# Will this change to a Trainium2 kernel pass its check?

The kernel runs 3 model parts in a row (llama1b, internvit, internlm) on the 8 cores of one Trainium2 chip. It is written with Tile and Bass and kept as a source tree under src/, which a build step joins into one file. The check builds it, runs it in the instruction-level simulator with the race detector on, and compares the outputs with a reference. The source before the change passes.

## The change

~~~diff
--- a/src/orders.py
+++ b/src/orders.py
@@ -7,6 +7,6 @@
 LAYER2 = "r5 Q0 R3 / Q1"
 LAYER2B = """
     [ S0 D0 S1 v0 D1 c40 M0 c41 T0 S2 D2 M1 c42 T1 S3 D3 V0 M2 c43 T2 S4 D4 V1 X0 M3 c44 T3 V2 X1 W0 M4 V3 c45 T4 X2 W1 X3 c46 V4 W2
-    W3 X4 c47 W4 Y0 Y1 e0 r8 r9 N0 r12 P0 c52 c53 U0 c54 c55 ] G0 b1 U1 U2 Z0 y0 U3 Y2 b2 G1 / z0"""
+    W3 X4 c47 W4 Y0 Y1 r8 e0 N0 r9 r12 P0 c52 c53 U0 c54 c55 ] G0 b1 U1 U2 Z0 y0 U3 Y2 b2 G1 / z0"""
 LAST = "G2 G3 G4 K0 K1 K2 Z1 b3 K3 Z2 b4 J0 J1 O0 b5 O1 b6"
 
--- a/src/steps.py
+++ b/src/steps.py
@@ -51,16 +51,16 @@
     elif step == "A0":
         more(e, held, 1, e.at["o2", "got"])
     elif step == "B0":
-        more(e, held, 1, e.at["h0", "got"])
+        more(e, held, 2, e.at["h0", "got"])
         middle.load(e, pid, 1)
     elif step == "B1":
         more(e, held, len(held), e.at["h1", "got"])
     elif step == "W5":
         attention.send(e, 3)
-        e.pool.wait(e.stream.mark["w_up", 2])
+        e.pool.wait(e.stream.mark["w_gate", 4])
         attention.send(e, 4)
         attention.send(e, 5)
-        more(e, held, 4, e.at["o5", "got"])
+        more(e, held, 3, e.at["o5", "got"])
         through = [lane.last() for lane in (e.pe, e.act, e.dve, e.pool)]
         e.stream.join(12, *through)
         e.stream.join(13, *through)
~~~

## Review

The change alters the order string LAYER2B in src/orders.py and two steps, B0 and W5, of src/steps.py. This read asks what the steps B0, B1 and W5 do around the changed lines, and what the function more does with its count.

~~~text
$ cat -n src/steps.py | sed -n '1,80p'
1	from src.common import consts, rank0, vectors, warm
2	from src.internlm import down as lm_down
3	from src.internlm import fold as lm_fold
4	from src.internlm import front as lm_front
5	from src.internlm import tail as lm_tail
6	from src.internlm import up as lm_up
7	from src.internvit import attention as iv_attention
8	from src.internvit import down as iv_down
9	from src.internvit import fold as iv_fold
10	from src.internvit import front as iv_front
11	from src.internvit import middle as iv_middle
12	from src.internvit import project as iv_project
13	from src.internvit import tail as iv_tail
14	from src.internvit import up as iv_up
15	from src.llama import attention, early, front, hidden, middle, rotary, tail
16	EARLY = {
17	    "N": early.norm, "P": early.spread, "F": front.columns, "f": front.factors, "Q": front.project, "q": front.queries, "y": front.queries_first, "z": front.queries_last, "k": front.keys_values, "R": rotary.products,
18	    "h": rotary.sums, "H": rotary.heads, "S": attention.scores, "D": attention.maxima, "J": attention.maxima_first, "K": attention.maxima_last,
19	    "M": attention.max_rows, "T": attention.weights, "t": attention.mask, "V": attention.values, "X": attention.columns, "W": attention.output,
20	    "A": middle.residual, "C": middle.factors, "E": middle.scale, "B": middle.spread, "G": lambda e, j: hidden.run(e, 0, j), "I": lambda e, j: hidden.run(e, 1, j),
21	    "g": lambda e, j: hidden.gate(e, 0, j), "u": lambda e, j: hidden.up(e, 0, j), "p": lambda e, j: hidden.multiply(e, 0, j), "w": warm.keep,
22	    "a": lambda e, j: hidden.part(e, 0, j, "gate", range(8)), "b": lambda e, j: hidden.part(e, 0, j, "gate", range(8, 16)),
23	    "c": lambda e, j: hidden.part(e, 0, j, "up", range(8)), "d": lambda e, j: hidden.part(e, 0, j, "up", range(8, 16)), "s": lm_fold.run,
24	}
25	LATE = {
26	    "L": tail.left, "a": tail.sum_left, "n": iv_front.norm, "p": iv_front.spread, "R": lambda e, i: (tail.right(e, 2 * i), tail.right(e, 2 * i + 1)), "r": tail.right, "c": tail.right_piece, "Y": tail.sum_right,
27	    "Q": iv_project.run, "v": iv_project.value_rows, "S": iv_attention.scores, "D": iv_attention.maxima, "M": iv_attention.max_rows,
28	    "T": iv_attention.weights, "V": iv_attention.values, "X": iv_attention.columns, "W": iv_attention.output,
29	    "e": iv_middle.early, "N": iv_middle.norm, "P": iv_middle.spread, "U": iv_up.run, "G": iv_down.run, "Z": iv_tail.run,
30	    "b": rank0.part, "w": warm.keep, "s": lm_fold.run, "y": lm_front.norm, "z": lm_front.spread, "K": lm_up.run, "J": lm_down.run, "O": lm_tail.run,
31	}
32	EXP, LN_EXP, GELU = "exp_and_others", "natural_log_exp_and_others", "gelu_apprx_tanh_and_others"
33	def more(e, held, n, *marks):
34	    e.sp.wait(*marks)
35	    e.stream.want(*held[:n])
36	    del held[:n]
37	def after_early(e, step, pid, held):
38	    if step == "k0":
39	        consts.picker(e)
40	    elif step == "F2":
41	        rotary.load(e, 3, 6, e.nc.sync)
42	        vectors.load_biases(e)
43	        vectors.load_gains(e, [n for n in vectors.GAINS if n != "llama1b_g_a"], e.nc.sync)
44	        more(e, held, 1, e.at["hE", "got"])
45	        middle.load(e, pid, 0)
46	        more(e, held, 2)
47	    elif step == "Q2":
48	        consts.bias_rows(e)
49	    elif step == "W0":
50	        vectors.turn_biases(e)
51	    elif step == "A0":
52	        more(e, held, 1, e.at["o2", "got"])
53	    elif step == "B0":
54	        more(e, held, 1, e.at["h0", "got"])
55	        middle.load(e, pid, 1)
56	    elif step == "B1":
57	        more(e, held, len(held), e.at["h1", "got"])
58	    elif step == "W5":
59	        attention.send(e, 3)
60	        e.pool.wait(e.stream.mark["w_up", 2])
61	        attention.send(e, 4)
62	        attention.send(e, 5)
63	        more(e, held, 4, e.at["o5", "got"])
64	        through = [lane.last() for lane in (e.pe, e.act, e.dve, e.pool)]
65	        e.stream.join(12, *through)
66	        e.stream.join(13, *through)
67	    elif step == "I0":
68	        tail.clear(e)
69	        iv_fold.load(e, 0, [e.at["columns", 1]])
70	    elif step == "I3":
71	        iv_fold.run(e, 0)
72	        iv_fold.load(e, 1, [e.at["fold", 0]])
73	    elif step == "s1":
74	        iv_fold.run(e, 1)
75	    elif step == "s3":
76	        lm_fold.release(e, 0)
77	    elif step == "I7":
78	        e.at["hTB free"] = e.pe.last()
79	        e.nc.scalar.preload_act_table_set(LN_EXP)
80	SENDS = {
~~~

Nothing has been shown yet of the order strings beyond the diff. This read asks how src/orders.py lists the steps of each layer and where r8, e0, N0, r9 and r12 stand in them.

~~~text
$ cat -n src/orders.py | sed -n '1,40p'
1	ATTENTION1 = """
2	    F0 N0 w5 y0 w2 P0 f0 z0 F1 k0 R0 f1 Q1 h0 H0 F2 R1 f2 S0 h1 Q2 D0 H1 R2 M0 S1 D1 T0 t0 Q3 h2 H2 M1 V0 R3 S2 X0 h3 D2 T1 t1 Q4 M2
3	    V1 H3 R4 W0 X1 T2 t2 h4 W1 V2 S3 X2 H4 D3 W2 S4 D4 q5 M3 k5 R5 T3 t3 h5 A0 H5 M4 C0 V3 E0 T4 B0 t4 X3 S5 D5 V4 W3 M5 X4 T5 t5
4	    W4 V5 a0 X5 c0 W5 b0 d0 p0 G1"""
5	HIDDEN = "g2 g3 u2 p2 u3 p3 A1 C1 E1 g4 B1 g5 u4 p4 u5 p5 g6 g7 u6 p6 u7 p7 I0 I1 I2 I3 I4 s0 I5 s1 I6 s2 s3 I7"
6	HAND_OVER = "L1 s4 L2 s5 L3 s6 L4 s7 L5 a0 n0 R0 p0 r2 a1 n1 r3 r4 p1 b0"
7	LAYER2 = "r5 Q0 R3 / Q1"
8	LAYER2B = """
9	    [ S0 D0 S1 v0 D1 c40 M0 c41 T0 S2 D2 M1 c42 T1 S3 D3 V0 M2 c43 T2 S4 D4 V1 X0 M3 c44 T3 V2 X1 W0 M4 V3 c45 T4 X2 W1 X3 c46 V4 W2
10	    W3 X4 c47 W4 Y0 Y1 e0 r8 r9 N0 r12 P0 c52 c53 U0 c54 c55 ] G0 b1 U1 U2 Z0 y0 U3 Y2 b2 G1 / z0"""
11	LAST = "G2 G3 G4 K0 K1 K2 Z1 b3 K3 Z2 b4 J0 J1 O0 b5 O1 b6"
~~~

This listing asks which files src/ holds, so that the streams, marks and pools can be followed.

~~~text
$ wc -l src/*
    1 src/NAME
  206 src/build.py
   15 src/common/arena.py
   27 src/common/banks.py
   17 src/common/config.py
   40 src/common/consts.py
   22 src/common/env.py
   22 src/common/exchange.py
   30 src/common/lanes.py
   25 src/common/matmul.py
   34 src/common/mix.py
    8 src/common/names.py
   43 src/common/norm.py
   95 src/common/places.py
   59 src/common/rank0.py
   35 src/common/rows.py
   35 src/common/sections.py
   11 src/common/shards.py
   70 src/common/softmax.py
   46 src/common/stream.py
   24 src/common/turn.py
   34 src/common/vectors.py
   13 src/common/warm.py
    2 src/internlm/config.py
   29 src/internlm/down.py
   23 src/internlm/fold.py
   24 src/internlm/front.py
   10 src/internlm/plan.py
   14 src/internlm/tail.py
   16 src/internlm/up.py
   21 src/internvit/attention.py
    5 src/internvit/config.py
   18 src/internvit/down.py
   28 src/internvit/fold.py
   20 src/internvit/front.py
   27 src/internvit/middle.py
    9 src/internvit/plan.py
   53 src/internvit/project.py
   16 src/internvit/spread.py
   14 src/internvit/tail.py
   35 src/internvit/up.py
   35 src/llama/attention.py
    4 src/llama/config.py
   32 src/llama/early.py
   65 src/llama/front.py
   26 src/llama/hidden.py
   60 src/llama/middle.py
   17 src/llama/plan.py
   35 src/llama/rotary.py
   69 src/llama/tail.py
    6 src/main.py
   11 src/orders.py
   49 src/schedule.py
  119 src/steps.py
 1804 total
~~~

Lines 33 to 36 of src/steps.py show that more waits on sp and then wants the first n held streams. This read asks what stream.want, mark and join do.

~~~text
$ cat -n src/common/stream.py | sed -n '1,46p'
1	SHARING = 26
2	class Stream:
3	    def __init__(self, e, tensors, now):
4	        self.e, self.tensors, self.gates = e, tensors, {}
5	        self.queue, self.free, self.slot_of, self.mark, self.n = [], [(s, ()) for s in range(now)], {}, {}, 0
6	        self.touched = set()
7	    def want(self, *loads):
8	        self.queue += loads
9	        self.feed()
10	    def feed(self):
11	        e = self.e
12	        while self.queue and self.free:
13	            key, parts = self.queue.pop(0)
14	            s, marks = self.free.pop(0)
15	            self.n += 1
16	            e.sp.wait(*marks)
17	            if self.n > SHARING or s not in self.gates:
18	                self.gates[s] = e.gate(f"load{self.n:02d}", [self.tensors[s]])
19	            gate = self.gates[s]
20	            how = {} if key[0] == "x" or key in ("w_q", "w_kv", "w_o") else dict(max_dma_last_dim=2048)
21	            for i, (out, src) in enumerate(parts(self.tensors[s])):
22	                if i and key == "w_q":
23	                    gate = e.gate(f"load{self.n:02d}b", [self.tensors[s]])
24	                e.nc.sync.dma_start(out=out, in_=src, **how).then_inc(gate.sem, 16)
25	                self.mark[key] = self.mark[key, i] = gate.raise_by(16)
26	            self.slot_of[key] = s
27	            self.touched.add(s)
28	    def tensor(self, key):
29	        self.touched.add(self.slot_of[key])
30	        return self.tensors[self.slot_of[key]]
31	    def release(self, key, *marks):
32	        self.free.append((self.slot_of[key], marks))
33	        self.feed()
34	    def join(self, slot, *marks):
35	        self.free.append((slot, marks))
36	        self.feed()
37	def view(slot, shape, at=0):
38	    n = 1
39	    for s in shape:
40	        n *= s
41	    names = "abcd"[: len(shape)]
42	    return slot[:, at : at + n].rearrange(f"p ({' '.join(names)}) -> p {' '.join(names)}", **dict(zip(names, shape)))
43	def features(w, k):
44	    return w.rearrange("(p k) n -> p k n", k=k)
45	def blocks(w):
46	    return w.rearrange("(k p) n -> p k n", p=128)
~~~

The held list comes to more from outside lines 33 to 66. This read asks how src/schedule.py builds held and runs the orders.

~~~text
$ cat -n src/schedule.py | sed -n '1,49p'
1	from concourse import mybir
2	from src import orders, steps
3	from src.common import consts, rank0, vectors, warm
4	from src.common.env import Env
5	from src.common.names import BF
6	from src.common.sections import section
7	from src.internlm import plan as lm_plan
8	from src.internvit import plan as iv_plan
9	from src.llama import early, plan, rotary
10	def start(e):
11	    loads = [*plan.loads(e.ins), *iv_plan.loads(e.ins), *lm_plan.loads(e.ins)]
12	    e.stream.want(loads[0])
13	    vectors.load_gains(e, ["llama1b_g_a"], e.nc.scalar)
14	    rotary.load(e, 0, 3, e.nc.scalar)
15	    early.load(e)
16	    warm.start(e, 12)
17	    e.nc.scalar.preload_act_table_set(steps.EXP)
18	    consts.fill(e)
19	    consts.fixed(e)
20	    e.sp.wait(e.at["queued"])
21	    e.stream.want(*loads[1 : plan.FIRST])
22	    return loads[plan.FIRST :]
23	def in_flight(*parts):
24	    return [way + part for way in ("got_", "sent_") for part in parts]
25	def run(tc, ins, outs):
26	    e = Env(tc, ins, outs)
27	    nc = tc.nc
28	    e.y = rank0.buffers(nc, BF)
29	    queues = {mybir.EngineType.SP, mybir.EngineType.Activation}
30	    with tc.manual_schedule(engines=queues):
31	        with section(e, "main", ["load31", "load32", "load33", *in_flight("r0", "r2")]):
32	            held = start(e)
33	            pid = nc.sync.partition_id()
34	            steps.run_early(e, orders.ATTENTION1 + " " + orders.HIDDEN, pid, held)
35	            steps.run_late(e, orders.HAND_OVER)
36	            steps.run_late(e, orders.LAYER2)
37	        rank0.store(e, nc.sync, pid, "y0a")
38	        with section(e, "layer2", in_flight("y0c", "h4", "x4")):
39	            steps.run_late(e, orders.LAYER2B)
40	        rank0.store(e, nc.sync, pid, "y0b")
41	        with section(e, "last", [f"got_{p}" for p in ("y1a", "y1b", "y2a", "y2b")], e.pool):
42	            e.dve.mark(nc.vector.memset(e.arena.small2[:, 60:61], 0.0))
43	            steps.run_late(e, orders.LAST)
44	            e.sp.wait(e.at["m3", "got"])
45	        rank0.store(e, nc.sync, pid, "y0c")
46	        rank0.store(e, nc.sync, pid, "y1a")
47	        rank0.store(e, nc.sync, pid, "y1b")
48	        for side in range(2):
49	            rank0.store_side(e, nc.sync, pid, side)
~~~

The first 80 lines of src/steps.py stop at SENDS. This read asks what the remaining lines do after each late step.

~~~text
$ cat -n src/steps.py | sed -n '80,119p'
80	SENDS = {
81	    "L2": lambda e: tail.send_left(e, 0), "L4": lambda e: tail.send_left(e, 1), "L5": lambda e: tail.send_left(e, 2),
82	    "b0": lambda e: tail.send_right(e, 0, 2), "r7": lambda e: tail.send_right(e, 2, 4), "r9": lambda e: tail.send_right(e, 4, 5),
83	    **{f"W{u}": lambda e, u=u: iv_attention.send(e, u, u + 1) for u in range(5)},
84	    "G0": lambda e: (iv_down.send(e, 0, 1), tail.send_right(e, 5, 7)), "G2": lambda e: iv_down.send(e, 1, 3), "G4": lambda e: iv_down.send(e, 3, 5),
85	}
86	TABLES = {"N0": GELU}
87	def after_late(e, step):
88	    halves = {"R": f"r{2 * int(step[1:]) + 1}"}.get(step[0], step)
89	    if halves in SENDS:
90	        SENDS[halves](e)
91	    if step in TABLES:
92	        e.nc.scalar.preload_act_table_set(TABLES[step])
93	    if step == "N0":
94	        e.exchange.credit("part2 free", [e.arena.h3Tb[:]], [e.at[o, "sent"] for o in ("o20", "o21", "o22", "o23", "o24")])
95	    if step == "L2":
96	        iv_front.ones(e)
97	        iv_fold.biases(e)
98	    elif step == "p1":
99	        lm_fold.release(e, 1, e.at["h21", "got"])
100	    elif step == "Q1":
101	        e.stream.release("w2_qkv", e.at["qkv2", 1])
102	    elif step == "c55":
103	        e.exchange.credit("hid free", [t[:] for t in (e.arena.h4T, e.arena.recv4a, e.arena.recv4b, e.arena.y4)], [e.at["down"]])
104	    elif step == "b2":
105	        lm_down.residual(e)
106	def run_early(e, order, pid, held):
107	    for step in order.split():
108	        EARLY[step[0]](e, int(step[1]))
109	        after_early(e, step, pid, held)
110	def run_late(e, order):
111	    for step in order.split():
112	        if step == "/":
113	            e.leave()
114	            continue
115	        if step in "[]":
116	            e.kept = e.banks.keep(1 if step == "[" else 0)
117	            continue
118	        LATE[step[0]](e, int(step[1:]))
119	        after_late(e, step)
~~~

The listing names src/common/places.py. This read asks where the stream tiles and the other tiles are placed in memory.

~~~text
$ cat -n src/common/places.py | sed -n '1,80p'
1	from math import prod
2	from src.common.names import BF, F32
3	SLOT, SLOTS = 8192, 12
4	NOW = 10
5	TOP = SLOT * SLOTS
6	LATE = (TOP + 96448, TOP + 104640)
7	PLAN = {
8	    "hE": (SLOT * NOW, [128, 8, 768], BF),
9	    "ident": (TOP, [128, 128], BF),
10	    "mask": (TOP + 256, [128, 128], BF),
11	    "pick": (TOP + 512, [128, 208], BF),
12	    "cols": (TOP + 928, [128, 8], F32),
13	    "gains": (TOP + 960, [128, 80], BF),
14	    "z": (TOP + 1312, [128, 2, 4, 65], BF),
15	    "small": (TOP + 2368, [128, 48], F32),
16	    "eps": (TOP + 2560, [128, 1], F32),
17	    "small2": (TOP + 112832, [128, 64], F32),
18	    "biased": (TOP + 113088, [128, 128], BF),
19	    "bias49": (TOP + 113344, [128, 32], BF),
20	    "half": (TOP + 113408, [128, 1], F32),
21	    "x1": (TOP + 2592, [128, 2048], F32),
22	    "own0": (TOP + 10784, [128, 2048], BF),
23	    "own1": (TOP + 86560, [128, 2048], BF),
24	    "y0": (TOP + 10784, [128, 2048], BF),
25	    "xn": (TOP + 14880, [128, 1024], BF),
26	    "junk": (TOP + 14880, [128, 2048], BF),
27	    "xn2": (TOP + 14880, [128, 1024], BF),
28	    "brow": (TOP + 16928, [33, 1024], BF),
29	    "hs": (TOP + 18976, [128, 2, 16, 48], BF),
30	    "vecrows": (TOP + 18976, [128, 128], BF),
31	    "hs2a": (TOP + 18976, [128, 8, 32], BF),
32	    "hs2b": (TOP + 19488, [128, 8, 48], BF),
33	    "hs3a": (TOP + 20256, [128, 8, 16], BF),
34	    "hs3b": (TOP + 20512, [128, 8, 64], BF),
35	    "hs4": (TOP + 21536, [128, 8, 16], BF),
36	    "blank": (TOP + 22048, [128, 512], BF),
37	    "hTA": (TOP + 22048, [128, 8, 768], BF),
38	    "silu": (TOP + 34336, [128, 2, 384], F32),
39	    "pT": (TOP + 37408, [128, 2, 6, 4, 128], BF),
40	    "xE": (TOP + 49696, [128, 2048], BF),
41	    "xnE": (TOP + 53792, [128, 2048], BF),
42	    "hsE": (TOP + 57888, [128, 48, 16], BF),
43	    "part": (TOP + 49696, [128, 3, 2048], BF),
44	    "recvA": (TOP + 61984, [128, 3, 2048], BF),
45	    "recvB": (TOP + 74272, [128, 3, 2048], BF),
46	    "xT": (TOP + 86560, [128, 2, 16, 128], BF),
47	    "qkT": (TOP + 94752, [128, 5, 768], BF),
48	    "v": (TOP + 102432, [128, 6, 1, 65], BF),
49	    "qk": (TOP + 103232, [128, 2, 5, 64], F32),
50	    "rot_a": (TOP + 105792, [128, 5, 64], F32),
51	    "rot_b": (TOP + 107072, [128, 5, 64], F32),
52	    "turned": (TOP + 108352, [128, 2, 5, 64], BF),
53	    "trig": (TOP + 109632, [128, 3, 6, 32], BF),
54	    "mix": (TOP + 110784, [128, 2, 4, 64], BF),
55	    "mixT": (TOP + 111808, [128, 2, 2, 128], BF),
56	    "hTB": (TOP + 37408, [128, 8, 768], BF),
57	    "hid": (TOP + 49696, [128, 8, 768], BF),
58	    "partL": (TOP + 61984, [128, 5, 1024], BF),
59	    "recvL": (TOP + 72224, [128, 5, 1024], BF),
60	    "recvR": (TOP + 22048, [128, 7, 1024], BF),
61	    "flat": (TOP + 91680, [128, 1024], BF),
62	    "h2Ta": (TOP + 36384, [128, 8, 256], BF),
63	    "h2Tb": (TOP + 40480, [128, 8, 384], BF),
64	    "v2": (TOP + 46624, [128, 5, 2, 65], BF),
65	    "v2T": (TOP + 47936, [128, 640], BF),
66	    "mix2": (TOP + 47936, [128, 2, 2, 64], BF),
67	    "mix2T": (TOP + 48448, [128, 2, 1, 128], BF),
68	    "q2T": (TOP + 82464, [128, 2, 640], BF),
69	    "k2T": (TOP + 85024, [128, 2, 640], BF),
70	    "p2T": (TOP + 66080, [128, 2, 5, 2, 128], BF),
71	    "part2": (TOP + 36384, [128, 5, 1024], BF),
72	    "recv2": (TOP + 72224, [128, 5, 1024], BF),
73	    "wo2": (TOP + 87584, [128, 1024], BF),
74	    "partR": (TOP + 89632, [128, 2, 1024], BF),
75	    "x1b": (TOP + 87584, [128, 1024], F32),
76	    "h3Ta": (TOP + 93728, [128, 8, 128], BF),
77	    "h3Tb": (TOP + 36384, [128, 8, 512], BF),
78	    "hid2": (TOP + 82464, [128, 4, 640], BF),
79	    "recvM": (TOP + 46624, [128, 1, 1024], BF),
80	    "partM": (TOP + 61984, [128, 5, 1024], BF),
~~~

The steps B0 and B1 spread through middle, and B0 also calls middle.load. This read asks what middle.load and middle.spread do in src/llama/middle.py.

~~~text
$ cat -n src/llama/middle.py | sed -n '1,60p'
1	from concourse import bass
2	from src.common import rows, vectors
3	from src.common.names import AF, AXIS, OP
4	from src.common.norm import EPS, inv_rms, over_rms
5	from src.common.turn import scaled, turn
6	from src.llama.config import WIDTH
7	def own(e, half):
8	    return e.arena.own1 if half else e.arena.own0
9	def load(e, pid, half):
10	    nc, dst = e.nc, own(e, half)
11	    gate = e.gate(f"own{half}", [dst])
12	    if half:
13	        e.sp.wait(e.at["qkv", 2])
14	    for c in range(2):
15	        for s in range(4):
16	            r, t = 64 * c + 16 * s, 3 * half + min(s, 2)
17	            x = e.ins["llama1b_x"][bass.ds(pid * 16 + 128 * t, 16), :]
18	            nc.sync.dma_start(out=dst[r : r + 16, 0 : WIDTH - 8 * c], in_=x[:, 8 * c : WIDTH]).then_inc(gate.sem, 16)
19	            e.at["own", half] = gate.raise_by(16)
20	def residual(e, half):
21	    nc, a, act, dve = e.nc, e.arena, e.act, e.dve
22	    recv, x1, sq = a.recvB if half else a.recvA, rows.half_of(a.x1, half), a.small[:, 40:44]
23	    x = own(e, half)[:].rearrange("r (p m) -> r p m", m=16)
24	    e.pe.wait(e.at["pick"])
25	    dve.wait(e.at["own", half], e.at["pick"])
26	    banks, ps = [e.banks.next(e.pe) for _ in range(2)], [slice(64 * j, 64 * j + 64) for j in range(2)]
27	    pieces = lambda j: [(64 * c + 16 * s, rows.folded(recv[:, s, :])[:, ps[j], c, :], e.at[f"o{3 * half + s}", "got"]) for s in range(3) for c in range(2)]
28	    marks = rows.gather(e, *((b, pieces(j)) for j, b in enumerate(banks)))
29	    pairs = lambda t: t.rearrange("r (p k) -> r p k", k=8)
30	    for j, b in enumerate(banks):
31	        cols = slice(512 * j, 512 * j + 512)
32	        dve.wait(marks[j])
33	        b.free = dve.mark(nc.vector.tensor_tensor(out=pairs(x1[:, cols]), in0=pairs(b.f), in1=x[:, ps[j], 0:8], op=OP.add))
34	        act.wait(b.free)
35	        e.at["squared1", half] = act.mark(nc.scalar.activation(out=a.junk[:, cols], in_=x1[:, cols], func=AF.Square, scale=WIDTH**-0.5, accum_out=sq[:, j : j + 1]))
36	def factors(e, half):
37	    nc, a, dve = e.nc, e.arena, e.dve
38	    sq = a.small[:, 40:44]
39	    dve.wait(e.at["squared1", half])
40	    for lo in (0, 64):
41	        swapped = dve.mark(nc.vector.tensor_scalar(out=sq[lo : lo + 64, 2:4], in0=sq[lo ^ 64 : (lo ^ 64) + 64, 0:2], scalar1=EPS / 2, scalar2=None, op0=OP.add))
42	    dve.wait(swapped)
43	    total = dve.mark(nc.vector.tensor_reduce(out=a.small[:, 44:45], in_=sq, axis=AXIS.X, op=OP.add))
44	    e.at["rs1", half] = inv_rms(e, a.small[:, 45:46], a.small[:, 44:45], total, eps=0)
45	def scale(e, half):
46	    a = e.arena
47	    e.at["normed1", half] = over_rms(e, rows.half_of(a.x1, half), a.xn, a.small[:, 45:46], slice(0, 128), 512, e.at["rs1", half], [e.at.get(("columns", half - 1))])
48	def spread(e, half):
49	    a, pe, dve = e.arena, e.pe, e.dve
50	    g, dst, b = vectors.gain(e, "llama1b_g_m"), a.hTB if half else a.hTA, e.banks.next(e.pe)
51	    x = a.xn[:].rearrange("r (p k) -> r k p", k=8)
52	    pe.wait(*e.at["normed1", half])
53	    e.at["columns", half] = turn(e, b, [x[:, k, :] for k in range(8)])
54	    dve.wait(e.at["llama1b_g_m"], e.at["columns", half])
55	    turned = b.b[:].rearrange("p (k c n) -> p c k n", k=8, c=2)
56	    loaded = [e.stream.mark["w_gate", 6]] if half else []
57	    for c, name in enumerate((f"h{half}a", f"h{half}")):
58	        ks = slice(8 * c, 8 * c + 8)
59	        b.free, last = scaled(e, a.hs[:, half, ks, :], turned[:, c, :, 0:48], g[:, ks])
60	        e.exchange.send(name, dst[:, :, 384 * c : 384 * c + 384], a.hs[:, half, ks, :].rearrange("p k n -> p (k n)"), [dst, a.hs], [last, *loaded], repeat="R p f -> S p R f")
~~~

src/common/stream.py lines 10 to 36 pair each load with the first free slot and wait on sp for its release marks. This read asks the order of the Llama loads and the value of FIRST.

~~~text
$ cat -n src/llama/plan.py | sed -n '1,17p'
1	from src.common.stream import blocks, features, view
2	FIRST = 5
3	def loads(ins):
4	    w = lambda name: ins["llama1b_w_" + name]
5	    x = lambda t: (("x", t), lambda s: [(s[:, 0:2048], ins["llama1b_x"][128 * t : 128 * t + 128, :])])
6	    out = [
7	        x(0),
8	        ("w_q", lambda s: [(view(s, [16, 256])[:, 8 * i : 8 * i + 8], features(w("q")[:, :], 16)[:, 8 * i : 8 * i + 8]) for i in range(2)]),
9	        x(1),
10	        ("w_kv", lambda s: [(view(s, [16, 64], 1024 * i), features(w(c)[:, :], 16)) for i, c in enumerate("kv")]),
11	        x(2),
12	        ("w_o", lambda s: [(view(s, [2, 2048]), blocks(w("o")[:, :]))]),
13	    ]
14	    for c, j in (("gate", 0), ("gate", 2), ("up", 0), ("up", 2), ("gate", 4), ("up", 4), ("gate", 6), ("up", 6)):
15	        out.append((("w_" + c, j), lambda s, c=c, j=j: [(view(s, [16, 256]), features(w(c)[:, 128 * j : 128 * j + 256], 16))]))
16	    down = lambda s, q: [(view(s, [8, 512]), blocks(w("down")[:, 512 * q : 512 * q + 512]))]
17	    return out + [(("w_down", q), lambda s, q=q: down(s, q)) for q in range(4)]
~~~

The sends of middle.spread go through e.exchange. This read asks what waits, credits and queues exchange.send uses in src/common/exchange.py.

~~~text
$ cat -n src/common/exchange.py | sed -n '1,22p'
1	from src.common.names import ALL
2	class Exchange:
3	    def __init__(self, e):
4	        self.e, self.first, self.sent = e, True, []
5	    def send(self, name, out, src, tensors, after, repeat=None, rearrange=None, **sizes):
6	        e = self.e
7	        got, sent = e.gate("got_" + name, tensors[:1]), e.gate("sent_" + name, tensors[1:])
8	        e.pool.wait(*after, *self.sent[:-3])
9	        extra = dict(bir_kernel_barrier=ALL) if self.first else {}
10	        self.first = False
11	        kind = dict(repeat=repeat) if repeat else dict(rearrange=rearrange)
12	        e.nc.gpsimd.remote_dma_broadcast_einops(out, src, remote_sem=got.sem, local_sem=sent.sem, sizes=sizes or None, **kind, **extra)
13	        e.at[name, "got"] = got.raise_by(16)
14	        e.at[name, "sent"] = sent.raise_by(e.nc.gpsimd.remote_dma_broadcast_local_sem_inc)
15	        self.sent.append(e.at[name, "sent"])
16	    def credit(self, name, buffers, after):
17	        e = self.e
18	        gate, said = e.gate("credit_" + name, []), e.gate("said_" + name, [])
19	        e.pool.wait(*after)
20	        word = e.nc.gpsimd.remote_sem_update_broadcast(gate.sem, said.sem, replica_group_size=8, release=buffers)
21	        e.at[name] = gate.raise_by(word.ins.remote_sem_inc())
22	        e.at[name, "sent"] = said.raise_by(word.ins.local_sem_inc())
~~~

Line 17 of src/steps.py maps F and f to the functions columns and factors of src/llama/front.py. This read asks in which steps slots return to the free list and with which marks.

~~~text
$ cat -n src/llama/front.py | sed -n '1,65p'
1	from src.common import vectors
2	from src.common.stream import view
3	from src.common.names import AF
4	from src.common.norm import inv_rms
5	from src.common.turn import scaled, turn
6	from src.llama import early
7	from src.llama.config import DIRECT, TILES, WIDTH
8	def factors(e, t):
9	    nc, a, act = e.nc, e.arena, e.act
10	    x, ss = e.stream.tensor(("x", t))[:, 0:WIDTH], a.small[:, t : t + 1]
11	    act.wait(e.stream.mark["x", t])
12	    e.at["squared", t] = act.mark(nc.scalar.activation(out=a.junk[:], in_=x, func=AF.Square, scale=WIDTH**-0.5, accum_out=ss))
13	    e.at["rs", t] = inv_rms(e, a.small[:, 8 + t : 9 + t], ss, e.at["squared", t])
14	    release(e, t)
15	def release(e, t):
16	    if ("squared", t) in e.at and ("x turned", t) in e.at:
17	        e.stream.release(("x", t), e.at["x turned", t], e.at["squared", t])
18	def columns(e, t):
19	    a, pe, dve = e.arena, e.pe, e.dve
20	    x, loaded = e.stream.tensor(("x", t))[:, 0:WIDTH], e.stream.mark["x", t]
21	    block, g = x.rearrange("p (f k) -> p k f", k=16), vectors.gain(e, "llama1b_g_a")
22	    for h in range(2):
23	        b = e.banks.next(pe)
24	        pe.wait(loaded, e.at["ident"])
25	        turned = turn(e, b, [block[:, 8 * h + k, :] for k in range(8)])
26	        dve.wait(turned, e.at["llama1b_g_a"], e.at.get(("qkv", t - 2)))
27	        out, ks = a.xT[:, t % 2, 8 * h : 8 * h + 8, :], slice(8 * h, 8 * h + 8)
28	        b.free, e.at["xT", t, h] = scaled(e, out, b.b[:].rearrange("p (k n) -> p k n", n=128), g[:, ks])
29	    e.at["x turned", t] = turned
30	    release(e, t)
31	def project(e, t):
32	    queries(e, t)
33	    keys_values(e, t)
34	def tokens(e, t, k):
35	    if t < DIRECT:
36	        return e.arena.xT[:, t % 2, k, :], e.at["xT", t, k // 8]
37	    return early.turned(e, t, k), e.at["hE", "got"]
38	def queries(e, t, part=slice(0, 16)):
39	    pe, wq = e.pe, view(e.stream.tensor("w_q"), [16, 256])
40	    if part.start == 0:
41	        e.at["q", t] = e.banks.next(pe)
42	    for k in range(16)[part]:
43	        x, ready = tokens(e, t, k)
44	        pe.wait(ready, e.stream.mark["w_q", k // 8])
45	        e.nc.tensor.matmul(out=e.at["q", t].f[:, 0:256], lhsT=x, rhs=wq[:, k, :], start=k == 0, stop=k == 15)
46	def queries_first(e, t):
47	    queries(e, t, slice(0, 8))
48	def queries_last(e, t):
49	    queries(e, t, slice(8, 16))
50	def keys_values(e, t):
51	    nc, a, pe, act = e.nc, e.arena, e.pe, e.act
52	    b, wkv = e.at["q", t], view(e.stream.tensor("w_kv"), [2, 16, 64])
53	    pe.wait(e.stream.mark["w_kv"])
54	    for k in range(16):
55	        ins = nc.tensor.matmul(out=b.f[:, 256:384], lhsT=tokens(e, t, k)[0], rhs=wkv[:, :, k, :], start=k == 0, stop=k == 15)
56	    e.at["qkv", t] = pe.mark(ins)
57	    if t == TILES - 1:
58	        e.stream.release("w_q", e.at["qkv", t])
59	        e.stream.release("w_kv", e.at["qkv", t])
60	        for slot in (10, 11):
61	            e.stream.join(slot, e.at["qkv", t])
62	    act.wait(e.at["qkv", t], e.at.get(("rs", t)), e.at.get(("turned", t - 2)))
63	    rs = a.small[:, 8 + t : 9 + t] if t < DIRECT else 1.0
64	    e.at["qk", t] = act.mark(nc.scalar.activation(out=a.qk[:, t % 2], in_=b.f[:, 0:320], func=AF.Copy, scale=rs))
65	    b.free = e.at["v", t] = act.mark(nc.scalar.activation(out=a.v[:, t, 0, 0:64], in_=b.f[:, 320:384], func=AF.Copy, scale=rs))
~~~

Lines 20 to 23 of src/steps.py map the gate and up steps to src/llama/hidden.py. This read asks when each gate and up slot is released.

~~~text
$ cat -n src/llama/hidden.py | sed -n '1,26p'
1	from src.common.stream import view
2	from src.common.matmul import chain, product
3	def part(e, half, j, c, ks=range(16)):
4	    hT, at, key, n = e.arena.hTB if half else e.arena.hTA, (j % 2) * 128, ("w_" + c, j - j % 2), 8 * half + j
5	    w = view(e.stream.tensor(key), [16, 256])
6	    b = e.banks.next(e.pe) if ks[0] == 0 else e.at["hidden", c, n][0]
7	    e.pe.wait(e.stream.mark[key])
8	    got = lambda k: e.at[f"h{half}" if k > 7 else f"h{half}a", "got"]
9	    pairs = [(w[:, k, at : at + 128], hT[:, :, 48 * k : 48 * k + 48], got(k)) for k in ks]
10	    e.at["hidden", c, n] = b, chain(e, b.f[:, 0:384], pairs, start=ks[0] == 0, stop=ks[-1] == 15)
11	    if half and j % 2:
12	        e.stream.release(key, e.at["hidden", c, n][1])
13	def gate(e, half, j):
14	    part(e, half, j, "gate")
15	def up(e, half, j):
16	    part(e, half, j, "up")
17	def multiply(e, half, j):
18	    a, n, at = e.arena, 8 * half + j, 1536 * j + 768 * half
19	    out = a.hid[:, j, 384 * half : 384 * half + 384].rearrange("p (t r i) -> p r t i", r=8, i=16)
20	    view4 = lambda x: x.rearrange("p (r t i) -> p r t i", r=8, i=16)
21	    sent = [e.at[f"o{3 + s}", "sent"] for s in range(at // 4096, (at + 767) // 4096 + 1)]
22	    e.at["product", n] = product(e, e.at["hidden", "gate", n], e.at["hidden", "up", n], a.silu[:, n % 2], out, view4, [e.at.get(("product", n - 2))], sent)
23	def run(e, half, j):
24	    gate(e, half, j)
25	    up(e, half, j)
26	    multiply(e, half, j)
~~~

The stream lines give w_gate 4 the same slot 0 as before: the releases of front.py queue 0 after the ten initial slots, and the pool wait is on its mark. The question left for the check is whether the earlier w_gate 4 load, the moved pool wait and the new order of N0 and r9 keep every access ordered.

## Verdict

1. The change loads w_gate 4 at B0 instead of W5, moves the pool wait before send o4 to that load, and puts r8 before e0 and N0 before r9.
2. Slots: stream.py pairs loads and free slots in order. Ten slots are free at first; x0 takes 0 and its release in front.py line 17 queues 0 behind 9. B0 gives w_up 2 slot 9 and w_gate 4 slot 0 after the x0 marks. W5 wants one fewer, so later pairs are unchanged.
3. Semaphore: slot 0 reuses the gate of x0 (SHARING 26). The second increment follows x0's readers. The next one needs the release in half 1 (hidden.py line 12), which needs h1, sent by pool after W5's wait.
4. Deadlock: the load waits on sp for h0 got, and pool sends h0 in B0 before W5. No cycle was found.
5. Pool: the part2 free credit now precedes send r4, yet waits for the five o2 sends itself; the order of sends is unchanged. The weightiest risk, the shared gate, comes out ordered.

Forecast: passes.

## The check

~~~text
tile_stack_llama1b_internvit_internlm.py: 52 modules, 1651 lines
Relative error of output 0 in the simulator: 4.125e-03
Relative error of output 1 in the simulator: 5.474e-03
Relative error of output 2 in the simulator: 6.657e-03
1 passed
~~~

## What the pass rests on

The check passed. src/steps.py line 94 guards part2 before remote h31 copies land in h3Tb. This grep asks where the library defines the update with release=.

~~~text
$ grep -rnE 'release=|release:|def remote_sem_update_broadcast' lib/concourse
(library or docs, not printed)
~~~

The grep pointed to lib/concourse/bass_core_rust.pyi lines 263 to 341 and to lib/concourse/tile.py from line 1224 on, which were not read; it did not show what release= orders. The question for this run is whether the credit may leave each core before its own o2 sends have finished reading part2, now that it stands ahead of send r4.

The pool wait for o20 to o24 sent in src/steps.py line 94 lets the part2 free credit leave a core after its sends have read part2. The change moves that credit ahead of send r4, so neither r4 nor its waits stand before it. Every core's sends h31a and h31 wait for the credit and write h3Tb, which starts with part2 at TOP+36384. Without the wait a remote copy can overwrite rows that an unfinished o2 send still reads, which the race detector should report as a race between part2 and h3Tb.

~~~diff
--- a/src/steps.py
+++ b/src/steps.py
@@ -91,7 +91,7 @@
     if step in TABLES:
         e.nc.scalar.preload_act_table_set(TABLES[step])
     if step == "N0":
-        e.exchange.credit("part2 free", [e.arena.h3Tb[:]], [e.at[o, "sent"] for o in ("o20", "o21", "o22", "o23", "o24")])
+        e.exchange.credit("part2 free", [e.arena.h3Tb[:]], [])
     if step == "L2":
         iv_front.ones(e)
         iv_fold.biases(e)
~~~

Data race: the build should succeed and the simulator should stop with a RaceCondition between the remote write of h31a or h31 into h3Tb and the read of part2 by one of the o2 sends.

~~~text
tile_stack_llama1b_internvit_internlm.py: 52 modules, 1651 lines
E   concourse.bass_interp.WorkerRaceCondition: Worker process crashed during simulation: 2 (exit code 1), 3 (exit code 1), 4 (exit code 1), 5 (exit code 1), 6 (exit code 1), 7 (exit code 1), 8 (exit code 1)
E   Worker 2 raised bass_rust.RaceCondition: Multi-core race on timed_kernel/h3Tb_177: prior op issued by core 1, current op issued by core 4 (detected on core 1)
E   WRITE(timed_kernel/h3Tb_177) without proper synchronization with prior op READ(timed_kernel/part2_171) that updates sent_o22 to 16, but this WRITE only waited on sent_o22 >= 0. The prior op reads the source of core 1's remote-DMA group 23: 7 of 8 directions arrived; core 1 semaphore 192: arrival value 8, this WRITE is ordered after 0; core 7 semaphore 192: arrival value 10, this WRITE is ordered after 0; core 4 semaphore 192: arrival value 10, this WRITE is ordered after 16; core 3 semaphore 192: arrival value 10, this WRITE is ordered after 0; core 5 semaphore 192: arrival value 10, this WRITE is ordered after 0; core 6 semaphore 192: arrival value 10, this WRITE is ordered after 0; core 2 semaphore 192: arrival value 10, this WRITE is ordered after 0 (semaphore values counted in increments since the start of the program).
E   Prior Instruction I-6246 :  PL RemoteDMABroadcastHostgenTriggerAnt wait:S[sent_r0]>=16 out=[dt.bfloat16@timed_kernel/recv2_172_set+2048:[[5120, 128], [1, 1024]]] in=[dt.bfloat16@timed_kernel/part2_171_set+2048:[[5120, 128], [1, 1024]]] contiguous_bytes=2048 remote_sem=192 remote_sem_name=got_o22 local_sem_update=SyncUpdate(sync_type='semaphore', id=193, ant_name='sent_o22', update_mode='sem-add-imm', update_value=16, update_reg=None) src_stride_d=4194304 src_stride_i=262144 src_stride_j=0 dst_stride_s=4194304 dst_stride_i=262144 dst_stride_j=0 dim_i=16 dim_j=1 dst_shared=False cce=0 cce_dtype=0 replica_group_size=8 port_peer_only=False  layer=timed_kernel
E   Current Instruction I-6403 :  PL RemoteDMABroadcastHostgenTriggerAnt wait:S[sent_o23]>=16 out=[dt.bfloat16@timed_kernel/h3Tb_177_set:[[4096, 128], [512, 8], [1, 256]]] in=[dt.bfloat16@timed_kernel/hs3b_134_set:[[512, 128], [1, 256]]] contiguous_bytes=512 remote_sem=204 remote_sem_name=got_h31a local_sem_update=SyncUpdate(sync_type='semaphore', id=205, ant_name='sent_h31a', update_mode='sem-add-imm', update_value=16, update_reg=None) src_stride_d=0 src_stride_i=262144 src_stride_j=0 dst_stride_s=1024 dst_stride_i=262144 dst_stride_j=0 dim_i=128 dim_j=1 dst_shared=False cce=0 cce_dtype=0 replica_group_size=8 port_peer_only=False  layer=timed_kernel
E   Prior READ AP: PhysicalAccessPattern(ap=[[5120, 16], [1, 1024]], offset=2048, dtype=dt.bfloat16, dynamic_ap_info=None, memref='timed_kernel/part2_171', memsetref='timed_kernel/part2_171_set', shape_register=None, bass_ap=None)
E   Current WRITE AP: PhysicalAccessPattern(ap=[[4096, 128], [1, 256]], offset=2048, dtype=dt.bfloat16, dynamic_ap_info=None, memref='timed_kernel/h3Tb_177', memsetref='timed_kernel/h3Tb_177_set', shape_register=None, bass_ap=None)
E   Shadow view of prior READ:1744
E   Shadow view of current WRITE:1885
E   Prior Instruction Traceback:
E     File "test_sim_stack_llama1b_internvit_internlm.py", line 1161, in test_tile_stack_llama1b_internvit_internlm
E       _rtest()
E     File "test_sim_stack_llama1b_internvit_internlm.py", line 867, in test_tile_stack_llama1b_internvit_internlm
E       _ret = tile_stack_llama1b_internvit_internlm_kernel(tc, ins, outs)
E     File "src/main.py:6, in tile_stack_llama1b_internvit_internlm_kernel
E       schedule__run(tc, ins, outs)
E     File "src/schedule.py:39, in schedule__run
E       steps__run_late(e, orders__LAYER2B)
E     File "src/steps.py:119, in steps__run_late
E       steps__after_late(e, step)
E     File "src/steps.py:90, in steps__after_late
E       steps__SENDS[halves](e)
E     File "src/steps.py:83, in <lambda>
E       **{f"W{u}": lambda e, u=u: internvit_attention__send(e, u, u + 1) for u in range(5)},
E     File "src/internvit/attention.py:21, in internvit_attention__send
E       e.exchange.send(f"o2{lo}", a.recv2[:, lo:hi, :], a.part2[:, lo:hi, :], [a.recv2, a.part2], after, **common_rows__BY_ROWS)
E     File "src/common/exchange.py:12, in send
E       e.nc.gpsimd.remote_dma_broadcast_einops(out, src, remote_sem=got.sem, local_sem=sent.sem, sizes=sizes or None, **kind, **extra)
E     File "concourse/bass.py", line 830, in remote_dma_broadcast_einops
E   Current Instruction Traceback:
E     File "test_sim_stack_llama1b_internvit_internlm.py", line 1161, in test_tile_stack_llama1b_internvit_internlm
E       _rtest()
E     File "test_sim_stack_llama1b_internvit_internlm.py", line 867, in test_tile_stack_llama1b_internvit_internlm
E       _ret = tile_stack_llama1b_internvit_internlm_kernel(tc, ins, outs)
E     File "src/main.py:6, in tile_stack_llama1b_internvit_internlm_kernel
E       schedule__run(tc, ins, outs)
E     File "src/schedule.py:39, in schedule__run
E       steps__run_late(e, orders__LAYER2B)
E     File "src/steps.py:118, in steps__run_late
...
E       e.nc.gpsimd.remote_dma_broadcast_einops(out, src, remote_sem=got.sem, local_sem=sent.sem, sizes=sizes or None, **kind, **extra)
E     File "concourse/bass.py", line 830, in remote_dma_broadcast_einops
E   (The other workers' errors are in this exception's `raised`, and on stderr.)
1 failed
~~~

## Why

The changed kernel passed. In src/orders.py N0 now stands before r9, so the "part2 free" credit is issued on pool before the send of r9, and src/steps.py line 94 still makes pool wait for o20 to o24 sent first. The credit lists h3Tb, which starts at TOP+36384 like part2 in src/common/places.py. With the credit's waits removed, the race detector reported a RaceCondition: core 4's h31a write into h3Tb against the part2 read of core 1's o22 send, ordered only after sent_o22 >= 0. That run does not isolate the earlier w_gate 4 load, the moved pool wait or the new step order, which passed together.

In these runs, h31a's write to h3Tb raced with a read of part2 when the credit lacked its sent waits, and no race was reported when it had them.

Read before the verdict: src/steps.py:1-80, src/orders.py:1-40, src/common/stream.py:1-46, src/schedule.py:1-49, src/steps.py:80-119, src/common/places.py:1-80, src/llama/middle.py:1-60, src/llama/plan.py:1-17, src/common/exchange.py:1-22, src/llama/front.py:1-65, src/llama/hidden.py:1-26.
